# Will this change to a Trainium2 kernel pass its check?

The kernel runs 3 model parts in a row (tinyllama, hgrn, minicpm2) on the 8 cores of one Trainium2 chip. It is written with Tile and Bass and kept as a source tree under src/, which a build step joins into one file. The check builds it, runs it in the instruction-level simulator with the race detector on, and compares the outputs with a reference. The source before the change passes.

## The change

~~~diff
--- a/src/common/sems.py
+++ b/src/common/sems.py
@@ -4,7 +4,7 @@
 NAMES = (
     *("fD", "eD", "fA", "eA"),
     *("cst", "vz", "vin", "g0", "cred"),
-    *("trig", "own", "kv", "sq", "ms", "rstd", "rope", "mx", "rcp", "nm", "pv", "mixed"),
+    *("trig", "own", "kv", "sq", "ms", "rstd", "rope", "mx", "rcp", "nm", "pv", "mixed", "late"),
     *("pay", "sqd", "powd", "dgd", "th", "tw", "hid"),
     *("hx", "tf", "rec", "ts", "ownd"),
     *("tn", "ta", "m3", "a3", "p3", "sc", "trig3", "sent3", "sent4", "sentx"),
@@ -17,6 +17,7 @@
     for name in FRESH:
         setattr(s, name, tc.alloc_semaphore(name, fresh=True))
     s.ld = [tc.alloc_semaphore(f"ld{i}") for i in range(LDS)]
+    s.q = [tc.alloc_semaphore(f"q{i}") for i in range(4)]
     s.xin = [tc.alloc_semaphore(f"xin{i}") for i in range(3)]
     s.arr = [tc.alloc_semaphore(f"arr{i}", fresh=True) for i in range(RXS + 1)]
     s.free = [tc.alloc_semaphore(f"free{i}", fresh=True) for i in range(RXS + 1)]
--- a/src/common/stream.py
+++ b/src/common/stream.py
@@ -1,4 +1,4 @@
-DMAS = (4, 4, 4, 4, 4, 4, 4, 4, 4, 4, 4, 4, 4, 4, 4, 4, 4, 4)
+DMAS = (0, 4, 4, 4, 4, 8, 4, 4, 4, 4, 4, 4, 4, 4, 4, 4, 4, 4)
 def fetch(k, n, parts, *after):
     sp = k.nc.sync
     assert len(parts) == DMAS[n]
--- a/src/hgrn/plan.py
+++ b/src/hgrn/plan.py
@@ -13,7 +13,8 @@
     stream.fetch(k, 8, stream.quarters(k.m.h_gate, k.ins["hgrn_w_mgate"], 12), *after)
     stream.fetch(k, 9, stream.quarters(k.m.h_up, k.ins["hgrn_w_mup"], 12))
 def down(k, *after):
-    stream.fetch(k, 10, stream.quarters(k.m.h_down, k.ins["hgrn_w_mdown"], 4), *after)
+    w, t = k.ins["hgrn_w_mdown"], k.m.h_down
+    stream.fetch(k, 10, [(t[:, :, c : c + 384], blocks(w[:, c : c + 384], 0, 4)) for c in range(0, 1536, 384)], *after)
 def own(k, c, rx, arrived):
     q, pid = k.nc.scalar, k.pid_act
     q.wait_ge(*arrived)
--- a/src/minicpm2/plan.py
+++ b/src/minicpm2/plan.py
@@ -24,6 +24,11 @@
     stream.fetch(k, 15, quarters(k.m.m_gate, k.ins["minicpm2_w_gate"], 12), *after)
     stream.fetch(k, 16, quarters(k.m.m_up, k.ins["minicpm2_w_up"], 12))
 def down(k, *after):
-    w = k.ins["minicpm2_w_down"]
-    stream.fetch(k, 17, [(k.m.m_down[:, i], w[at : at + 128, :]) for i, at in enumerate(HIDDEN)], *after)
+    w, t = k.ins["minicpm2_w_down"], k.m.m_down
+    parts = []
+    for c in range(0, 1536, 768):
+        cols = slice(c, c + 768)
+        parts.append((t[:, 0:3, cols], blocks(w[:, cols], 0, 3)))
+        parts.append((t[:, 3, cols], w[HIDDEN[3] : HIDDEN[3] + 128, cols]))
+    stream.fetch(k, 17, parts, *after)
 
--- a/src/schedule.py
+++ b/src/schedule.py
@@ -24,6 +24,7 @@
     t_plan.o(k)
     t_plan.gate_up(k, 0)
     t_plan.gate_up(k, 1)
+    t_plan.gate_up(k, 2)
     consts.first(k)
     embed.pack(k)
     e0 = 0
@@ -43,15 +44,15 @@
             nd, na = nd + on_d, na + (not on_d)
             turned[u - 2] = (s.eD, nd) if on_d else (s.eA, na)
         if u >= 3:
-            attend.mix(k, u - 3, turned[u - 3], 2 if u >= 11 else 0)
-    for t in range(3):
-        na = project.qkv(k, t, na, e0 + 2 * t + 2)
-        if t:
-            nd = project.flip(k, t - 1, nd)
-            seen[t - 1] = nd
-    nd = project.flip(k, 2, nd)
-    seen[2] = nd
-    for u in range(15):
+            attend.mix(k, u - 3, turned[u - 3], (s.mixed, 2) if u >= 11 else (s.late, 2) if u >= 5 else None)
+    na = project.qkv(k, 0, na, e0 + 2)
+    na = project.qkv(k, 1, na, e0 + 4)
+    nd = seen[0] = project.flip(k, 0, nd)
+    project.late(k, 2, e0 + 6, lambda b: step(b // 4) if b % 4 == 3 else None)
+    nd = seen[1] = project.flip(k, 1, nd)
+    for u in range(4, 15):
+        if u == 6:
+            nd = seen[2] = project.flip(k, 2, nd)
         step(u)
         if u == 10:
             attend.collect(k, 8, 0, 192, 0, 0)
@@ -92,11 +93,10 @@
         exchange.gather(k, 2 + c, m.txp[:, c], s.sent[c])
         exchange.let_go(k, c)
         sums(c, 192, 2, 1 + c, 0)()
-    t_plan.gate_up(k, 2, exchange.arrived(k, 3))
-    t_plan.down(k, (s.kv, 34))
-    h_plan.gates(k, (s.fD, nd))
+    t_plan.down(k, (s.kv, 34), exchange.arrived(k, 1))
+    h_plan.gates(k, (s.fD, nd), exchange.arrived(k, 3))
     h_plan.o(k)
-    h_plan.gate_up(k, exchange.arrived(k, 1))
+    h_plan.gate_up(k)
     h_plan.down(k)
     def key(j):
         def run():
@@ -109,12 +109,13 @@
         steps[2:2] = [root(c, 16, 8, 2048, c)]
         steps[4:4] = [spread(c, c)]
         if c:
-            steps[7:7] = [close.step(k, 0, 4, 32, summed, y0)]
-            steps[11:11] = [sums(0, 192, 2, 3, 16), rows.step(k, 0, 512, ROWS0, lambda: (s.eD, y0[0]), 0, y0d[0], s.root0)]
+            steps += [close.step(k, 0, 4, 32, summed, y0)]
         nd = pipeline.run(nd, steps)
         u += 6
         gated = nd
         nd, na = t_feed.down(k, c, nd, na, u, 16 * c)
+        if c:
+            sums(0, 192, 2, 3, 16)()
         pool.wait_ge(s.eD, nd)
         pool.wait_ge(s.eA, na)
         exchange.scatter(k, 4 + c, m.txr[:, 0:3072].rearrange("p (s f) -> p s f", s=8), s.sentr[0])
@@ -125,34 +126,38 @@
     m_plan.values(k, (s.fA, na), exchange.arrived(k, 7))
     m_plan.o(k)
     gates.biases(k)
-    for c in range(2):
-        gates.gain(k, c, exchange.view(k, 6 + c, 384), exchange.arrived(k, 6 + c), fed)
-        h_plan.own(k, c, exchange.view(k, 6 + c, 384), exchange.arrived(k, 6 + c))
-        steps = gates.steps(k, c, rb(c))
-        steps[1:1] = [root(c, 32, 6, 1536, 2 + c)]
-        steps[3:3] = [spread(c, 2 + c)]
-        if c == 0:
-            steps[4:4] = [close.step(k, 1, 5, 32, summed, y0)]
-        else:
-            steps[5:5] = [rows.step(k, 1, 512, ROWS0, lambda: (s.eD, y0[1]), 0, y0d[1], s.root0)]
-        nd = pipeline.run(nd, steps)
-        if c == 0:
-            sums(1, 192, 2, 4, 16)()
-            for j in range(12):
-                key(j)()
-            turned = na
-    for c in range(2):
+    def mix(c):
+        nonlocal nd, na
         nd, na = h_mix.run(k, c, nd, na, (s.sentr[0], 32))
         pool.wait_ge(s.eD, nd)
         pool.wait_ge(s.eA, na)
         pool.wait_ge(s.raw[c], 16)
         exchange.scatter(k, 8 + c, m.txr[:, 2304 * c : 2304 * c + 2304].rearrange("p (s f) -> p s f", s=8), s.sentr[c])
         exchange.let_go(k, 6 + c)
-    nd0, na0 = nd, na
-    for c in range(2):
+    def gate(c, extra):
+        nonlocal nd
+        gates.gain(k, c, exchange.view(k, 6 + c, 384), exchange.arrived(k, 6 + c), fed)
+        h_plan.own(k, c, exchange.view(k, 6 + c, 384), exchange.arrived(k, 6 + c))
+        steps = gates.steps(k, c, rb(c))
+        steps[1:1] = [root(c, 32, 6, 1536, 2 + c)]
+        steps[3:3] = [spread(c, 2 + c)]
+        nd = pipeline.run(nd, [*steps, *extra])
+    def merged(c):
+        nonlocal nd
         merge.prepare(k, c)
         nd = pipeline.run(nd, [merge.mixed(k, c, 8 + c, 48, summed, 2 + c)])
         sums(c, 96, 3, 5 + c, 32)()
+    gate(0, [rows.step(k, 0, 512, ROWS0, lambda: (s.eD, y0[0]), 0, y0d[0], s.root0), close.step(k, 1, 5, 32, summed, y0)])
+    sums(1, 192, 2, 4, 16)()
+    for j in range(12):
+        key(j)()
+    turned = na
+    mix(0)
+    gate(1, [rows.step(k, 1, 512, ROWS0, lambda: (s.eD, y0[1]), 0, y0d[1], s.root0)])
+    merged(0)
+    mix(1)
+    nd0, na0 = nd, na
+    merged(1)
     merge.residual(k, nd)
     m_plan.small(k)
     m_plan.gate_up(k, (s.fA, na0), (s.eD, nd0), exchange.arrived(k, 11))
--- a/src/tinyllama/attend.py
+++ b/src/tinyllama/attend.py
@@ -50,7 +50,7 @@
     out = bank(m, 6 + h // 2)[lo : lo + 64, 128 * i : 128 * i + 128]
     nc.tensor.wait_ge(*turned)
     if taken:
-        nc.tensor.wait_ge(s.mixed, taken)
+        nc.tensor.wait_ge(*taken)
     for r in range(i + 1):
         op = nc.tensor.matmul(out, m.v[:, r, :], m.pT[:, u % 3, 128 * r : 128 * r + 128], start=r == 0, stop=r == i, skip_group_check=True)
     op.then_inc(s.pv, 1)
--- a/src/tinyllama/plan.py
+++ b/src/tinyllama/plan.py
@@ -9,7 +9,8 @@
     rows = lambda key: ins[f"tinyllama_{key}"][:, :].rearrange("(p k) n -> p k n", p=128)
     for i, key in enumerate(("w_k", "w_v")):
         k.nc.sync.dma_start(out=m.t_kv[:, i], in_=rows(key)).then_inc(k.s.kv, 16)
-    stream.fetch(k, 0, [(m.t_qkv[:, 4 * i : 4 * i + 4, 0:256], rows("w_q")[:, 4 * i : 4 * i + 4]) for i in range(4)])
+    for i in range(4):
+        k.nc.sync.dma_start(out=m.t_qkv[:, 4 * i : 4 * i + 4, 0:256], in_=rows("w_q")[:, 4 * i : 4 * i + 4]).then_inc(k.s.q[i], 16)
 def small(k):
     sp, m, ins = k.nc.sync, k.m, k.ins
     for i, key in enumerate(("cos", "sin")):
@@ -26,7 +27,10 @@
     stream.fetch(k, 2 + i, parts, *after)
 def down(k, *after):
     w, t = k.ins["tinyllama_w_down"], k.m.t_down
-    parts = [(t[:, 2 * i : 2 * i + 2], blocks(w, 256 * i, 2)) for i in range(2)]
-    parts += [(t[0:96, 4 + i], w[512 + 96 * i : 608 + 96 * i, :]) for i in range(2)]
+    parts = []
+    for c in range(4):
+        cols = slice(512 * c, 512 * c + 512)
+        parts.append((t[:, 0:4, cols], blocks(w[:, cols], 0, 4)))
+        parts.append((t[0:96, 4:6, cols], blocks(w[:, cols], 512, 2, 96)))
     stream.fetch(k, 5, parts, *after)
 
--- a/src/tinyllama/project.py
+++ b/src/tinyllama/project.py
@@ -1,31 +1,52 @@
 from concourse import mybir
-from src.common import rope, stream
+from src.common import rope
 from src.common.arena import BF16, bank
 from src.tinyllama.config import HEADS, NB
 ACTF = mybir.ActivationFunctionType
-def qkv(k, t, na, seen, between=lambda b: None):
+def qkv(k, t, na, seen):
     nc, m, s = k.nc, k.m, k.s
-    ps = bank(m, 3 + na % 3)
     nc.tensor.wait_ge(s.eD, seen)
-    nc.tensor.wait_ge(*stream.loaded(k, 0))
-    nc.tensor.wait_ge(s.kv, 34)
     if na >= 3:
         nc.tensor.wait_ge(s.eA, na - 2)
+    ps = bank(m, 3 + na % 3)
     for b in range(NB):
-        op = nc.tensor.matmul(ps[:, 0:384], m.hT[:, b, t * 128 : t * 128 + 128], m.t_qkv[:, b, :], start=b == 0, stop=b == NB - 1)
-        if b == NB - 1:
-            op.then_inc(s.fA, 1)
-        between(b)
+        if t == 0 and b % 4 == 0:
+            nc.tensor.wait_ge(s.q[b // 4], 16)
+        if t == 0 and b == 0:
+            nc.tensor.wait_ge(s.kv, 34)
+        op = _block(k, t, b, ps)
+    op.then_inc(s.fA, 1)
     nc.scalar.wait_ge(s.rstd, 2)
     nc.scalar.wait_ge(s.fA, na + 1)
+    _scale(k, t, ps).then_inc(s.eA, 1)
+    _turn(k, t, (s.eA, na + 1))
+    return na + 1
+def late(k, t, seen, between):
+    nc, m, s = k.nc, k.m, k.s
+    nc.tensor.wait_ge(s.eD, seen)
+    ps = bank(m, 7)
+    for b in range(NB):
+        op = _block(k, t, b, ps)
+        if b == NB - 1:
+            op.then_inc(s.late, 1)
+        between(b)
+    nc.scalar.wait_ge(s.late, 1)
+    _scale(k, t, ps).then_inc(s.late, 1)
+    _turn(k, t, (s.late, 2))
+def _block(k, t, b, ps):
+    m = k.m
+    return k.nc.tensor.matmul(ps[:, 0:384], m.hT[:, b, t * 128 : t * 128 + 128], m.t_qkv[:, b, :], start=b == 0, stop=b == NB - 1, skip_group_check=True)
+def _scale(k, t, ps):
+    m, act = k.m, k.nc.scalar
     flat = m.qk[:, t].rearrange("p h e -> p (h e)")
-    nc.scalar.activation(out=flat[:, 0:256], in_=ps[:, 0:256], func=ACTF.Copy, scale=m.rs[:, 3 + t : 4 + t])
-    nc.scalar.activation(out=flat[:, 256:320], in_=ps[:, 256:320], func=ACTF.Copy, scale=m.rs[:, t : t + 1])
-    nc.scalar.activation(out=m.v[:, t, :], in_=ps[:, 320:384], func=ACTF.Copy, scale=m.rs[:, t : t + 1]).then_inc(s.eA, 1)
+    act.activation(out=flat[:, 0:256], in_=ps[:, 0:256], func=ACTF.Copy, scale=m.rs[:, 3 + t : 4 + t])
+    act.activation(out=flat[:, 256:320], in_=ps[:, 256:320], func=ACTF.Copy, scale=m.rs[:, t : t + 1])
+    return act.activation(out=m.v[:, t, :], in_=ps[:, 320:384], func=ACTF.Copy, scale=m.rs[:, t : t + 1])
+def _turn(k, t, scaled):
+    nc, m, s = k.nc, k.m, k.s
     nc.vector.wait_ge(s.trig, 32)
-    nc.vector.wait_ge(s.eA, na + 1)
+    nc.vector.wait_ge(*scaled)
     rope.turn(k, m.turned[:, t], m.qk[:, t], m.trig[:, 0, t], m.trig[:, 1, t], m.rope[:, t % 2], s.rope, 3 * t)
-    return na + 1
 def flip(k, t, nd):
     nc, m, s = k.nc, k.m, k.s
     pt = bank(m, nd % 3, BF16)[:, 0:384].rearrange("p (j t) -> p j t", j=3)
~~~

## Review

The diff moves the third query-key-value projection into bank 7 and reorders the steps of src/schedule.py around it. The first question is which order the tensor, scalar and vector engines receive these steps in, and which counts the calls in src/schedule.py pass along.

~~~text
$ cat -n src/schedule.py | sed -n '1,80p'
1	from src.common import consts, exchange, norm, pipeline, rows
2	from src.hgrn import feed as h_feed
3	from src.hgrn import gates, merge
4	from src.hgrn import mix as h_mix
5	from src.hgrn import plan as h_plan
6	from src.minicpm2 import attend as m_attend
7	from src.minicpm2 import enter, keys
8	from src.minicpm2 import feed as m_feed
9	from src.minicpm2 import plan as m_plan
10	from src.minicpm2 import project as m_project
11	from src.tinyllama import attend, close, embed
12	from src.tinyllama import feed as t_feed
13	from src.tinyllama import mix as t_mix
14	from src.tinyllama import plan as t_plan
15	from src.tinyllama import project
16	ROWS0 = [192 * j + 96 * h for h in range(2) for j in range(2)]
17	ROWS1 = [96 * j for j in range(3)]
18	def attention(k):
19	    m, s, pool = k.m, k.s, k.nc.gpsimd
20	    consts.matrices(k)
21	    t_plan.x(k)
22	    t_plan.qkv(k)
23	    t_plan.small(k)
24	    t_plan.o(k)
25	    t_plan.gate_up(k, 0)
26	    t_plan.gate_up(k, 1)
27	    consts.first(k)
28	    embed.pack(k)
29	    e0 = 0
30	    nd, na = embed.run(k, e0), 0
31	    nd = consts.vectors(k, nd)
32	    seen, exped, turned = {}, {}, {}
33	    def step(u):
34	        nonlocal nd, na
35	        if u < 12:
36	            na = attend.scores(k, u, na, seen[u // 4], turned.get(u - 3))
37	            exped[u] = na
38	        if 1 <= u < 13:
39	            attend.weigh(k, u - 1, exped[u - 1])
40	        if 2 <= u < 14:
41	            on_d = u % 2 == 0
42	            attend.turn(k, u - 2, nd if on_d else na)
43	            nd, na = nd + on_d, na + (not on_d)
44	            turned[u - 2] = (s.eD, nd) if on_d else (s.eA, na)
45	        if u >= 3:
46	            attend.mix(k, u - 3, turned[u - 3], 2 if u >= 11 else 0)
47	    for t in range(3):
48	        na = project.qkv(k, t, na, e0 + 2 * t + 2)
49	        if t:
50	            nd = project.flip(k, t - 1, nd)
51	            seen[t - 1] = nd
52	    nd = project.flip(k, 2, nd)
53	    seen[2] = nd
54	    for u in range(15):
55	        step(u)
56	        if u == 10:
57	            attend.collect(k, 8, 0, 192, 0, 0)
58	            attend.collect(k, 8, 192, 256, 1, 0)
59	            pool.wait_ge(s.mixed, 1)
60	            exchange.gather(k, 0, m.txp[:, 0], s.sent[0])
61	    attend.collect(k, 12, 256, 384, 1, 64)
62	    pool.wait_ge(s.mixed, 3)
63	    exchange.gather(k, 1, m.txp[:, 1], s.sent[1])
64	    return nd, na
65	def layers(k, y0d, y1d):
66	    m, s, pool = k.m, k.s, k.nc.gpsimd
67	    nd, na = attention(k)
68	    at, y0, y1 = {}, {}, {}
69	    def sums(c, n, blocks, sqd, sent):
70	        def run():
71	            nonlocal na
72	            na = norm.sums(k, c, na, n, blocks, (s.sqd, sqd), sent)
73	            at["summed"] = na
74	        return run
75	    def root(c, got, owners, d, r):
76	        def run():
77	            nonlocal na
78	            na = norm.root(k, c, na, got, owners, d, r)
79	        return run
80	    def spread(c, r):
~~~

The order is printed: the old code projects blocks 0 to 2 and flips them before step(0), and the diff puts steps inside the third projection. From the diff's call project.flip, which bank, buffer and wait does flip use, and how does src/tinyllama/project.py pass counts?

~~~text
$ cat -n src/tinyllama/project.py | sed -n '1,45p'
1	from concourse import mybir
2	from src.common import rope, stream
3	from src.common.arena import BF16, bank
4	from src.tinyllama.config import HEADS, NB
5	ACTF = mybir.ActivationFunctionType
6	def qkv(k, t, na, seen, between=lambda b: None):
7	    nc, m, s = k.nc, k.m, k.s
8	    ps = bank(m, 3 + na % 3)
9	    nc.tensor.wait_ge(s.eD, seen)
10	    nc.tensor.wait_ge(*stream.loaded(k, 0))
11	    nc.tensor.wait_ge(s.kv, 34)
12	    if na >= 3:
13	        nc.tensor.wait_ge(s.eA, na - 2)
14	    for b in range(NB):
15	        op = nc.tensor.matmul(ps[:, 0:384], m.hT[:, b, t * 128 : t * 128 + 128], m.t_qkv[:, b, :], start=b == 0, stop=b == NB - 1)
16	        if b == NB - 1:
17	            op.then_inc(s.fA, 1)
18	        between(b)
19	    nc.scalar.wait_ge(s.rstd, 2)
20	    nc.scalar.wait_ge(s.fA, na + 1)
21	    flat = m.qk[:, t].rearrange("p h e -> p (h e)")
22	    nc.scalar.activation(out=flat[:, 0:256], in_=ps[:, 0:256], func=ACTF.Copy, scale=m.rs[:, 3 + t : 4 + t])
23	    nc.scalar.activation(out=flat[:, 256:320], in_=ps[:, 256:320], func=ACTF.Copy, scale=m.rs[:, t : t + 1])
24	    nc.scalar.activation(out=m.v[:, t, :], in_=ps[:, 320:384], func=ACTF.Copy, scale=m.rs[:, t : t + 1]).then_inc(s.eA, 1)
25	    nc.vector.wait_ge(s.trig, 32)
26	    nc.vector.wait_ge(s.eA, na + 1)
27	    rope.turn(k, m.turned[:, t], m.qk[:, t], m.trig[:, 0, t], m.trig[:, 1, t], m.rope[:, t % 2], s.rope, 3 * t)
28	    return na + 1
29	def flip(k, t, nd):
30	    nc, m, s = k.nc, k.m, k.s
31	    pt = bank(m, nd % 3, BF16)[:, 0:384].rearrange("p (j t) -> p j t", j=3)
32	    nc.tensor.wait_ge(s.rope, 3 * t + 3)
33	    nc.tensor.wait_ge(s.eD, nd - 2)
34	    for j in range(2):
35	        nc.tensor.transpose(pt[:, j, :], m.turned[:, t, 2 * j : 2 * j + 2, :].rearrange("p h e -> p (h e)"), m.ident[:])
36	    for half in range(2):
37	        op = nc.tensor.transpose(pt[64 * half : 64 * half + 64, 2, :], m.turned[:, t, HEADS, :], m.ident[:])
38	    op.then_inc(s.fD, 1)
39	    nc.vector.wait_ge(s.fD, nd + 1)
40	    nc.vector.tensor_copy(out=m.qkT[:, :, t * 128 : t * 128 + 128], in_=pt).then_inc(s.eD, 1)
41	    return nd + 1
~~~

flip takes bank nd % 3, waits s.rope at 3 * t + 3 on tensor and for s.eD at nd - 2. The diff places attend.mix and scores around late in bank 7. Which banks, counts and engines do the steps of src/tinyllama/attend.py use?

~~~text
$ cat -n src/tinyllama/attend.py | sed -n '1,80p'
1	from concourse import mybir
2	from src.common.arena import BF16, bank
3	from src.tinyllama.config import HEADS
4	ALU, ACTF, AX = mybir.AluOpType, mybir.ActivationFunctionType, mybir.AxisListType
5	def scores(k, u, na, seen, turned):
6	    nc, m, s = k.nc, k.m, k.s
7	    i, h = divmod(u, HEADS)
8	    n, lo, at = 128 * (i + 1), 64 * (h % 2), slice(128 * i, 128 * i + 128)
9	    ps = bank(m, 3 + na % 3)
10	    nc.tensor.wait_ge(s.eD, seen)
11	    nc.tensor.wait_ge(s.eA, na - 2)
12	    nc.tensor.matmul(ps[:, at], m.ident[:], m.causal[:], start=True, stop=False, skip_group_check=True)
13	    nc.tensor.matmul(ps[:, 0:n], m.qkT[lo : lo + 64, h // 2, at], m.qkT[lo : lo + 64, 2, 0:n], start=False, stop=True, skip_group_check=True).then_inc(s.fA, 1)
14	    nc.vector.wait_ge(s.fA, na + 1)
15	    nc.vector.tensor_reduce(out=m.nmx[:, u : u + 1], in_=ps[:, 0:n], axis=AX.X, op=ALU.max, negate=True).then_inc(s.mx, 1)
16	    nc.scalar.wait_ge(s.mx, u + 1)
17	    if turned:
18	        nc.scalar.wait_ge(*turned)
19	    nc.scalar.activation(out=m.e[:, u % 3, 0:n], in_=ps[:, 0:n], func=ACTF.Exp, bias=m.nmx[:, u : u + 1], accum_out=m.esum[:, u : u + 1]).then_inc(s.eA, 1)
20	    return na + 1
21	def weigh(k, u, exped):
22	    nc, m, s = k.nc, k.m, k.s
23	    n = 128 * (u // HEADS + 1)
24	    nc.vector.wait_ge(s.eA, exped)
25	    nc.vector.reciprocal(out=m.rcp[:, u : u + 1], in_=m.esum[:, u : u + 1]).then_inc(s.rcp, 1)
26	    nc.vector.wait_ge(s.rcp, u + 1)
27	    nc.vector.tensor_scalar(out=m.e[:, u % 3, 0:n], in0=m.e[:, u % 3, 0:n], scalar1=m.rcp[:, u : u + 1], scalar2=None, op0=ALU.mult).then_inc(s.nm, 1)
28	def turn(k, u, t):
29	    nc, m, s = k.nc, k.m, k.s
30	    i, on_d = u // HEADS, u % 2 == 0
31	    n = 128 * (i + 1)
32	    pt = bank(m, t % 3 + (0 if on_d else 3), BF16)[:, 0:n]
33	    nc.tensor.wait_ge(s.nm, u + 1)
34	    nc.tensor.wait_ge(s.eD if on_d else s.eA, t - 2)
35	    for r in range(i + 1):
36	        op = nc.tensor.transpose(pt[:, 128 * r : 128 * r + 128], m.e[:, u % 3, 128 * r : 128 * r + 128], m.ident[:])
37	    op.then_inc(s.fD if on_d else s.fA, 1)
38	    e = nc.vector if on_d else nc.scalar
39	    e.wait_ge(s.fD if on_d else s.fA, t + 1)
40	    if u >= 3:
41	        e.wait_ge(s.pv, u - 2)
42	    if on_d:
43	        nc.vector.tensor_copy(out=m.pT[:, u % 3, 0:n], in_=pt).then_inc(s.eD, 1)
44	    else:
45	        nc.scalar.activation(out=m.pT[:, u % 3, 0:n], in_=pt, func=ACTF.Copy).then_inc(s.eA, 1)
46	def mix(k, u, turned, taken):
47	    nc, m, s = k.nc, k.m, k.s
48	    i, h = divmod(u, HEADS)
49	    lo = 64 * (h % 2)
50	    out = bank(m, 6 + h // 2)[lo : lo + 64, 128 * i : 128 * i + 128]
51	    nc.tensor.wait_ge(*turned)
52	    if taken:
53	        nc.tensor.wait_ge(s.mixed, taken)
54	    for r in range(i + 1):
55	        op = nc.tensor.matmul(out, m.v[:, r, :], m.pT[:, u % 3, 128 * r : 128 * r + 128], start=r == 0, stop=r == i, skip_group_check=True)
56	    op.then_inc(s.pv, 1)
57	def collect(k, part, first, last, c, to):
58	    nc, m, s = k.nc, k.m, k.s
59	    nc.scalar.wait_ge(s.pv, part)
60	    acc = m.ps[:, 6 * 512 : 8 * 512].rearrange("p (j t) -> p j t", j=2)[:, :, first:last]
61	    out = m.txp[:, c].rearrange("p (j t) -> p j t", j=2)[:, :, to : to + last - first]
62	    nc.scalar.activation(out=out, in_=acc, func=ACTF.Copy).then_inc(s.mixed, 1)
~~~

Only heads 2 and 3 of attend.mix write bank 7, from step 5 on, and collect reads banks 6 and 7. Hazards so far: bank 7 reuse, the moved loads, the s.rope count, and the gate and mix order. Where does src/common/arena.py, named in both imports, place these tiles?

~~~text
$ cat -n src/common/arena.py | sed -n '1,80p'
1	from types import SimpleNamespace
2	from concourse import mybir
3	F32, BF16 = mybir.dt.float32, mybir.dt.bfloat16
4	EPS = 1e-6
5	RA, RB, RC, RD = (24576 * i for i in range(4))
6	RAT, RBT, RDT = RA + 23040, RB + 23040, RD + 15360
7	RXS, RX = 4, 6144
8	RX0 = 4 * 24576
9	TXR = RX0 + RXS * RX
10	X0 = TXR + 9216
11	H0 = X0 + 12288
12	Y0 = H0 + 15360
13	W0 = Y0 + 12288
14	E0 = W0 + 16896
15	C0 = E0 + 8448
16	Z0 = C0 + 12928
17	BYTES = Z0 + 1280
18	HT, WT = H0 + 12288, W0 + 13824
19	TABLE = {
20	    "rx": (RX0, [128, RXS, 3072], BF16),
21	    "txr": (TXR, [128, 4608], BF16),
22	    "t_qkv": (RA, [128, 16, 384], BF16),
23	    "t_o": (RA + 12288, [128, 16, 256], BF16),
24	    "t_gate": (RB, [128, 16, 704], BF16),
25	    "t_up": (RC, [128, 16, 704], BF16),
26	    "t_kv": (RD, [128, 2, 16, 64], BF16),
27	    "t_down": (RD, [128, 6, 2048], BF16),
28	    "h_yuf": (RA, [128, 3, 12, 192], BF16),
29	    "h_o": (RA + 13824, [96, 2, 1536], BF16),
30	    "h_gate": (H0, [128, 12, 512], BF16),
31	    "h_up": (Y0, [128, 12, 512], BF16),
32	    "h_down": (X0, [128, 4, 1536], BF16),
33	    "m_kraw": (RB, [128, 24, 5, 64], BF16),
34	    "m_qkv": (RB + 15360, [128, 12, 320], BF16),
35	    "kT": (RC, [128, 12, 640], BF16),
36	    "m_o": (RC + 15360, [64, 3, 1536], BF16),
37	    "m_v": (RD, [128, 24, 5, 64], BF16),
38	    "m_gate": (RA, [128, 12, 480], BF16),
39	    "m_up": (RA + 11520, [128, 12, 480], BF16),
40	    "m_down": (RB, [128, 4, 1536], BF16),
41	    "xt": (X0, [128, 3, 2048], BF16),
42	    "hT": (H0, [128, 16, 384], BF16),
43	    "junk": (Y0, [128, 2048], BF16),
44	    "qk": (Y0, [128, 3, 5, 64], F32),
45	    "turned": (Y0 + 3840, [128, 3, 5, 64], BF16),
46	    "v": (Y0 + 5760, [128, 3, 64], BF16),
47	    "qkT": (Y0 + 6144, [128, 3, 384], BF16),
48	    "e": (Y0 + 8448, [128, 3, 384], BF16),
49	    "rope": (W0, [128, 2, 4, 160], F32),
50	    "own": (W0 + 5120, [96, 4, 256], BF16),
51	    "pT": (W0 + 7168, [128, 3, 384], BF16),
52	    "hid": (W0, [128, 6, 384], BF16),
53	    "tg": (W0 + 7680, [128, 2, 192], F32),
54	    "th": (W0 + 9216, [128, 2, 192], F32),
55	    "tw": (W0 + 10752, [128, 2, 192], F32),
56	    "tu": (W0 + 12288, [128, 2, 192], F32),
57	    "x1": (W0 + 13824, [128, 2, 384], F32),
58	    "rxa": (W0 + 3072, [128, 2304], BF16),
59	    "hx": (RDT, [128, 2, 12, 192], BF16),
60	    "zf": (W0, [96, 2, 192], F32),
61	    "tf": (W0 + 1536, [96, 2, 192], F32),
62	    "keep": (W0 + 3072, [96, 2, 192], F32),
63	    "zu": (W0 + 4608, [96, 2, 192], F32),
64	    "trail": (W0 + 6144, [96, 2, 2, 192], F32),
65	    "zy": (W0 + 9216, [96, 2, 192], F32),
66	    "ty": (W0 + 10752, [96, 2, 192], F32),
67	    "ts": (RAT, [96, 2, 2, 192], BF16),
68	    "raw2": (E0, [128, 2, 3, 96], BF16),
69	    "own2": (E0 + 1152, [128, 2, 3, 96], F32),
70	    "own2g": (E0 + 3456, [128, 2, 3, 96], F32),
71	    "x2": (E0 + 5760, [128, 2, 3, 96], F32),
72	    "xs": (E0 + 8064, [128, 3, 24], F32),
73	    "ident": (C0, [128, 128], BF16),
74	    "ones": (C0 + 256, [128, 128], BF16),
75	    "causal": (C0 + 512, [128, 128], BF16),
76	    "identf": (C0 + 768, [128, 128], F32),
77	    "onesf": (C0 + 1280, [128, 128], F32),
78	    "half": (C0 + 1792, [128, 1], F32),
79	    "eps": (C0 + 1824, [128, 1], F32),
80	    "parity": (C0 + 1856, [8, 2], F32),
~~~

Printed tiles: t_gate spans RB up to RB+22528 and t_up the like in RC, with no early tenant there so far; t_kv lies under t_down in RD. How does src/common/stream.py, changed in DMAS, turn a fetch number into a semaphore and a count?

~~~text
$ cat -n src/common/stream.py | sed -n '1,40p'
1	DMAS = (4, 4, 4, 4, 4, 4, 4, 4, 4, 4, 4, 4, 4, 4, 4, 4, 4, 4)
2	def fetch(k, n, parts, *after):
3	    sp = k.nc.sync
4	    assert len(parts) == DMAS[n]
5	    for w in after:
6	        sp.wait_ge(*w)
7	    for out, in_ in parts:
8	        sp.dma_start(out=out, in_=in_).then_inc(k.s.ld[n], 16)
9	def loaded(k, n):
10	    return k.s.ld[n], 16 * DMAS[n]
11	def blocks(w, first, count, p=128):
12	    return w[first : first + count * p, :].rearrange("(k p) n -> p k n", p=p)
13	def quarters(tile, w, nb):
14	    n = nb // 4
15	    return [(tile[:, n * i : n * i + n], blocks(w, 128 * n * i, n)) for i in range(4)]
16	def halves(tile, w, nb):
17	    n = nb // 2
18	    return [(tile[:, n * i : n * i + n], blocks(w, 128 * n * i, n)) for i in range(2)]
~~~

Each fetch number has its own s.ld semaphore and loaded returns it with the count 16 * DMAS[n]. The new parts call blocks, and late uses bank 7. Which files import blocks from stream, who waits on load 0, and who else names bank 6 or 7 or their PSUM columns?

~~~text
$ grep -rnE 'bank\(m, ?[0-9a-z/ ]*[67]|bank\(k?\.?m, [b-z]|m\.ps\[|import .*(blocks|quarters)|stream import|k, 0\)|s\.ld\[|s\.rope\b' src
src/minicpm2/feed.py:29:        pt = bank(m, nd % 3, BF16)[0:24, 0 : 128 * n]
src/minicpm2/project.py:8:    ps = bank(m, nd % 3)[0:24, 0:320]
src/minicpm2/project.py:25:    rope.turn(k, m.new3[:, 0:4], m.qkv3[:, 0:4], m.trig3[:, 0], m.trig3[:, 1], m.rope3, s.rope, roped)
src/minicpm2/project.py:29:    pt = bank(m, nd % 3, BF16)[:, 0:96].rearrange("p (i t) -> p i t", i=4)
src/minicpm2/project.py:30:    nc.tensor.wait_ge(s.rope, roped)
src/minicpm2/plan.py:2:from src.common.stream import blocks, halves, quarters
src/minicpm2/attend.py:8:    ps = m.ps[0:ROWS, 6 * 512 : 6 * 512 + PAST + 1]
src/minicpm2/attend.py:21:    ps = m.ps[0:ROWS, 6 * 512 : 6 * 512 + PAST + 1]
src/minicpm2/attend.py:34:    pt = bank(m, nd % 3, BF16)[:, 0 : BLK * ROWS].rearrange("p (k r) -> p k r", k=BLK)
src/minicpm2/attend.py:45:    ps = bank(m, nd % 3)[:, 0:ROWS]
src/schedule.py:25:    t_plan.gate_up(k, 0)
src/common/arena.py:135:def bank(m, i, dtype=F32):
src/common/arena.py:136:    t = m.ps[:, i * 512 : (i + 1) * 512]
src/common/stream.py:8:        sp.dma_start(out=out, in_=in_).then_inc(k.s.ld[n], 16)
src/common/stream.py:10:    return k.s.ld[n], 16 * DMAS[n]
src/common/rows.py:5:    pt = lambda t: bank(m, t % 3, BF16)[0:96, 0:n]
src/common/consts.py:46:    pt = bank(m, nd % 3, BF16)[:, 0:64]
src/common/fold.py:3:    return bank(m, t % 3)[:, 0:f]
src/common/ffn.py:23:                op = nc.tensor.matmul(bank(m, t % 3)[0:n, 0:tok], weights[i](b), x(b), start=b == 0, stop=b == nb - 1)
src/common/ffn.py:31:            nc.vector.tensor_tensor(out=(m.tg, m.tu)[i][0:n, w, 0:tok], in0=bank(m, t % 3)[0:n, 0:tok], in1=rb[0][0:n], op=ALU.mult).then_inc(s.eD, 1)
src/common/ffn.py:51:        ps = bank(m, t % 3 + (0 if on_d else 3))[:, 0:384].rearrange("p (j t) -> p j t", j=2)
src/common/ffn.py:74:    ps = bank(m, nd % 3)[:, 0:192].rearrange("p (i m t) -> p i m t", i=2, m=4)
src/common/ffn.py:99:    ps = bank(m, nd % 3)[:, 0:288]
src/tinyllama/mix.py:9:    ps = bank(m, nd % 3)[:, 0:384].rearrange("p (j t) -> p j t", j=2)
src/tinyllama/project.py:10:    nc.tensor.wait_ge(*stream.loaded(k, 0))
src/tinyllama/project.py:27:    rope.turn(k, m.turned[:, t], m.qk[:, t], m.trig[:, 0, t], m.trig[:, 1, t], m.rope[:, t % 2], s.rope, 3 * t)
src/tinyllama/project.py:31:    pt = bank(m, nd % 3, BF16)[:, 0:384].rearrange("p (j t) -> p j t", j=3)
src/tinyllama/project.py:32:    nc.tensor.wait_ge(s.rope, 3 * t + 3)
src/tinyllama/plan.py:3:from src.common.stream import blocks
src/tinyllama/embed.py:22:            pt = bank(m, n % 3, BF16).rearrange("p (b t) -> p b t", b=8)
src/tinyllama/attend.py:32:    pt = bank(m, t % 3 + (0 if on_d else 3), BF16)[:, 0:n]
src/tinyllama/attend.py:50:    out = bank(m, 6 + h // 2)[lo : lo + 64, 128 * i : 128 * i + 128]
src/tinyllama/attend.py:60:    acc = m.ps[:, 6 * 512 : 8 * 512].rearrange("p (j t) -> p j t", j=2)[:, :, first:last]
src/hgrn/gates.py:22:    place = lambda t: bank(m, t % 3)[0:96, 0:384].rearrange("p (i t) -> p i t", i=2)
src/hgrn/plan.py:3:from src.common.stream import blocks, halves
~~~

blocks is imported in the three plan files, load 0 had one waiter, now replaced, and bank 7 is named by attend.mix and collect, plus a region of src/minicpm2/attend.py that starts at bank 6 and is PAST + 1 columns wide. Which further tiles of src/common/arena.py lie in RB, RC, RD or W0 during attention?

~~~text
$ cat -n src/common/arena.py | sed -n '81,142p'
81	    "vraw": (C0 + 1888, [64, 128], BF16),
82	    "vec": (C0 + 2144, [128, 64], F32),
83	    "g0": (C0 + 2400, [128, 16], BF16),
84	    "trig": (C0 + 2432, [128, 2, 3, 32], BF16),
85	    "ss": (C0 + 2816, [128, 4], F32),
86	    "rs": (C0 + 2848, [128, 8], F32),
87	    "nmx": (C0 + 2880, [128, 12], F32),
88	    "esum": (C0 + 2944, [128, 12], F32),
89	    "rcp": (C0 + 3008, [128, 12], F32),
90	    "txp": (C0 + 3072, [128, 2, 384], BF16),
91	    "txw": (C0 + 4608, [96, 2, 512], BF16),
92	    "txs": (C0 + 6656, [1, 2, 192], F32),
93	    "stat": (C0 + 8192, [8, 2, 192], F32),
94	    "ms": (C0 + 9728, [96, 2, 2], F32),
95	    "rtok": (C0 + 9760, [96, 2, 2], F32),
96	    "bias": (C0 + 9792, [96, 2], F32),
97	    "rb": (C0 + 9824, [128, 2, 192], F32),
98	    "sq": (C0 + 11360, [128, 384], BF16),
99	    "diag": (C0 + 12128, [96, 2, 96], F32),
100	    "xr": (RDT, [128, 8, 72], F32),
101	    "x3": (RDT + 2304, [128, 288], BF16),
102	    "h3": (RDT + 2880, [128, 288], BF16),
103	    "x4": (RDT + 3456, [128, 288], F32),
104	    "qkv3": (RDT + 4608, [24, 5, 64], F32),
105	    "rows2": (RDT + 4608, [24, 1536], BF16),
106	    "new3": (RDT + 5888, [24, 5, 64], BF16),
107	    "rope3": (RDT + 6560, [24, 4, 128], F32),
108	    "qblk": (WT, [128, 940], BF16),
109	    "pT3": (WT + 1888, [128, 5, 72], BF16),
110	    "mixT": (WT + 2624, [64, 3, 24], BF16),
111	    "pick": (WT + 2784, [24, 72], BF16),
112	    "p3": (HT, [72, 641], BF16),
113	    "tg3": (HT + 1312, [128, 96], F32),
114	    "th3": (HT + 1696, [128, 96], F32),
115	    "tw3": (HT + 2080, [128, 96], F32),
116	    "tu3": (HT + 2464, [128, 96], F32),
117	    "hid3": (HT + 2848, [128, 4, 24], BF16),
118	    "tx3": (RBT, [128, 2, 288], BF16),
119	    "vexp": (RBT + 1152, [72, 128], BF16),
120	    "sq3": (Z0, [128, 288], BF16),
121	    "y2": (Z0, [128, 288], BF16),
122	    "diag3": (Z0 + 576, [72, 72], BF16),
123	    "knew": (Z0 + 736, [128, 12], BF16),
124	    "trig3": (Z0 + 768, [24, 2, 32], BF16),
125	    "top3": (Z0 + 896, [72, 3], F32),
126	    "r3": (Z0 + 928, [24, 4], F32),
127	    "diag24": (Z0 + 960, [24, 24], F32),
128	    "rb24": (Z0 + 1056, [128, 2, 24], F32),
129	}
130	def open_all(nc, base, psum):
131	    m = SimpleNamespace(ps=psum)
132	    for name, (at, shape, dtype) in TABLE.items():
133	        setattr(m, name, nc.alloc_sbuf_tensor_at(name, shape, dtype, offset=base + at))
134	    return m
135	def bank(m, i, dtype=F32):
136	    t = m.ps[:, i * 512 : (i + 1) * 512]
137	    return t if dtype == F32 else t.bitcast(dtype)
~~~

RB and RC show no attention-time tile besides t_gate and t_up below offset 22528, so the early third load has no printed attention-time neighbour. The m.rope tile has two halves and late's block 2 takes half 0 again. How does src/common/rope.py count s.rope and on which engine?

~~~text
$ cat -n src/common/rope.py | sed -n '1,20p'
1	from concourse import mybir
2	ALU = mybir.AluOpType
3	def turn(k, out, x, cos, sin, tmp, done, at):
4	    v = k.nc.vector
5	    p, h, _ = x.shape
6	    lo, hi = x[:, :, 0:32], x[:, :, 32:64]
7	    c, s = (y.unsqueeze(1).to_broadcast([p, h, 32]) for y in (cos, sin))
8	    t = [tmp[:, i, :].rearrange("p (h n) -> p h n", h=h) for i in range(4)]
9	    for i, (a, b) in enumerate(((lo, c), (hi, s), (hi, c), (lo, s))):
10	        op = v.tensor_tensor(out=t[i], in0=a, in1=b, op=ALU.mult)
11	    op.then_inc(done, 1)
12	    v.wait_ge(done, at + 1)
13	    v.tensor_tensor(out=out[:, :, 0:32], in0=t[0], in1=t[1], op=ALU.subtract).then_inc(done, 1)
14	    v.tensor_tensor(out=out[:, :, 32:64], in0=t[2], in1=t[3], op=ALU.add).then_inc(done, 1)
~~~

The diff also interleaves gates, mixes and merges in the second half of src/schedule.py, and moves sums, close and rows steps. In what order did those steps run before the change, and which counts were passed to each?

~~~text
$ cat -n src/schedule.py | sed -n '80,159p'
80	    def spread(c, r):
81	        def run():
82	            nonlocal na
83	            na = norm.spread(k, c, na, r)
84	            at["rb", c] = na
85	        return run
86	    summed = lambda: at["summed"]
87	    rb = lambda c: lambda: at["rb", c]
88	    at["summed"] = 0
89	    for c in range(2):
90	        nd = t_mix.run(k, c, nd, exchange.view(k, c, 384), exchange.arrived(k, c), 16, summed())
91	        pool.wait_ge(s.pay, 1 + c)
92	        exchange.gather(k, 2 + c, m.txp[:, c], s.sent[c])
93	        exchange.let_go(k, c)
94	        sums(c, 192, 2, 1 + c, 0)()
95	    t_plan.gate_up(k, 2, exchange.arrived(k, 3))
96	    t_plan.down(k, (s.kv, 34))
97	    h_plan.gates(k, (s.fD, nd))
98	    h_plan.o(k)
99	    h_plan.gate_up(k, exchange.arrived(k, 1))
100	    h_plan.down(k)
101	    def key(j):
102	        def run():
103	            nonlocal na
104	            na = keys.pair(k, j, na)
105	        return run
106	    u = 0
107	    for c in range(2):
108	        steps = t_feed.hidden(k, c, u, 2 + c, rb(c))
109	        steps[2:2] = [root(c, 16, 8, 2048, c)]
110	        steps[4:4] = [spread(c, c)]
111	        if c:
112	            steps[7:7] = [close.step(k, 0, 4, 32, summed, y0)]
113	            steps[11:11] = [sums(0, 192, 2, 3, 16), rows.step(k, 0, 512, ROWS0, lambda: (s.eD, y0[0]), 0, y0d[0], s.root0)]
114	        nd = pipeline.run(nd, steps)
115	        u += 6
116	        gated = nd
117	        nd, na = t_feed.down(k, c, nd, na, u, 16 * c)
118	        pool.wait_ge(s.eD, nd)
119	        pool.wait_ge(s.eA, na)
120	        exchange.scatter(k, 4 + c, m.txr[:, 0:3072].rearrange("p (s f) -> p s f", s=8), s.sentr[0])
121	        exchange.let_go(k, 2 + c)
122	    fed = na
123	    m_plan.keys(k, (s.fD, gated))
124	    m_plan.qkv(k)
125	    m_plan.values(k, (s.fA, na), exchange.arrived(k, 7))
126	    m_plan.o(k)
127	    gates.biases(k)
128	    for c in range(2):
129	        gates.gain(k, c, exchange.view(k, 6 + c, 384), exchange.arrived(k, 6 + c), fed)
130	        h_plan.own(k, c, exchange.view(k, 6 + c, 384), exchange.arrived(k, 6 + c))
131	        steps = gates.steps(k, c, rb(c))
132	        steps[1:1] = [root(c, 32, 6, 1536, 2 + c)]
133	        steps[3:3] = [spread(c, 2 + c)]
134	        if c == 0:
135	            steps[4:4] = [close.step(k, 1, 5, 32, summed, y0)]
136	        else:
137	            steps[5:5] = [rows.step(k, 1, 512, ROWS0, lambda: (s.eD, y0[1]), 0, y0d[1], s.root0)]
138	        nd = pipeline.run(nd, steps)
139	        if c == 0:
140	            sums(1, 192, 2, 4, 16)()
141	            for j in range(12):
142	                key(j)()
143	            turned = na
144	    for c in range(2):
145	        nd, na = h_mix.run(k, c, nd, na, (s.sentr[0], 32))
146	        pool.wait_ge(s.eD, nd)
147	        pool.wait_ge(s.eA, na)
148	        pool.wait_ge(s.raw[c], 16)
149	        exchange.scatter(k, 8 + c, m.txr[:, 2304 * c : 2304 * c + 2304].rearrange("p (s f) -> p s f", s=8), s.sentr[c])
150	        exchange.let_go(k, 6 + c)
151	    nd0, na0 = nd, na
152	    for c in range(2):
153	        merge.prepare(k, c)
154	        nd = pipeline.run(nd, [merge.mixed(k, c, 8 + c, 48, summed, 2 + c)])
155	        sums(c, 96, 3, 5 + c, 32)()
156	    merge.residual(k, nd)
157	    m_plan.small(k)
158	    m_plan.gate_up(k, (s.fA, na0), (s.eD, nd0), exchange.arrived(k, 11))
159	    m_plan.down(k)
~~~

turn is wholly on vector; it reads its four temporaries in the two operations that raise its second and third s.rope counts. flip(0)'s vector copy waits for a tensor transpose behind s.rope at 3, closing half 0 before late. Which tiles and waits does h_mix.run, moved before gate(1), have?

~~~text
$ cat -n src/hgrn/mix.py | sed -n '1,80p'
1	from src.common import ffn, stream
2	from src.hgrn.config import TURNS, unit_place
3	def run(k, c, nd, na, sent):
4	    m, s = k.m, k.s
5	    weights = lambda i, b: m.h_o[:, i, 128 * b : 128 * b + 128]
6	    parts = m.txr[:, 2304 * c : 2304 * c + 2304]
7	    ready = [(s.ts, c + 1), stream.loaded(k, 7)]
8	    return ffn.down(k, nd, na, TURNS, 2, lambda i: m.ts[:, c, i, :], weights, lambda p: unit_place(parts, p), ready, sent)
~~~

The second half now runs gate(0), mix(0), gate(1), merged(0), mix(1), merged(1). In src/hgrn/gates.py, whose steps the diff calls in this order, which tiles, banks and semaphore counts do gain and steps write per chunk c?

~~~text
$ cat -n src/hgrn/gates.py | sed -n '1,80p'
1	from concourse import mybir
2	from src.common import stream
3	from src.common.arena import bank
4	from src.common.consts import VEC, column
5	from src.hgrn.config import NB
6	ALU, ACTF = mybir.AluOpType, mybir.ActivationFunctionType
7	def biases(k):
8	    at = VEC["hgrn_b_f"][0]
9	    both = k.m.vec[0:96, at : at + 2]
10	    k.nc.vector.tensor_scalar(out=k.m.bias[:], in0=both, scalar1=0.5, scalar2=0.75, op0=ALU.mult, op1=ALU.add).then_inc(k.s.rec, 1)
11	def gain(k, c, rx, arrived, read):
12	    nc, m, s = k.nc, k.m, k.s
13	    nc.vector.wait_ge(*arrived)
14	    nc.vector.wait_ge(s.fA, read)
15	    for b in range(NB):
16	        x = rx[:, b // 2, 192 * (b % 2) : 192 * (b % 2) + 192]
17	        nc.vector.tensor_scalar(out=m.hx[:, c, b, :], in0=x, scalar1=column(k, "hgrn_g_a", b), scalar2=None, op0=ALU.mult).then_inc(s.hx, 1)
18	def steps(k, c, rb):
19	    nc, m, s = k.nc, k.m, k.s
20	    v, r = nc.vector, 1 + 4 * c
21	    rms = m.rb[0:96, c].unsqueeze(1).to_broadcast([96, 2, 192])
22	    place = lambda t: bank(m, t % 3)[0:96, 0:384].rearrange("p (i t) -> p i t", i=2)
23	    first = {}
24	    def fill(q, w):
25	        def write(t):
26	            if q == 0:
27	                nc.tensor.wait_ge(*stream.loaded(k, 6))
28	            nc.tensor.wait_ge(s.eD, t - 2)
29	            for i in range(2):
30	                for b in range(NB):
31	                    if q == 0 and i == 0:
32	                        nc.tensor.wait_ge(s.hx, NB * c + b + 1)
33	                    op = nc.tensor.matmul(place(t)[:, i, :], m.h_yuf[:, w, b, 96 * i : 96 * i + 96], m.hx[:, c, b, :], start=b == 0, stop=b == NB - 1, skip_group_check=True)
34	            op.then_inc(s.fD, 1)
35	        return write
36	    def scale(q, z):
37	        def write(t):
38	            first[q] = t + 1
39	            if q == 0:
40	                v.wait_ge(s.eA, rb())
41	                v.wait_ge(s.ts, c)
42	            v.wait_ge(s.fD, t + 1)
43	            v.tensor_tensor(out=z[:], in0=place(t), in1=rms, op=ALU.mult).then_inc(s.eD, 1)
44	            if q == 0:
45	                nc.scalar.wait_ge(s.eD, t + 1)
46	                for i in range(2):
47	                    op = nc.scalar.activation(out=m.tf[:, i], in_=m.zf[:, i], func=ACTF.Tanh, scale=0.5, bias=m.bias[:, i : i + 1])
48	                op.then_inc(s.tf, 1)
49	            if q == 2:
50	                nc.scalar.wait_ge(s.eD, t + 1)
51	                nc.scalar.activation(out=m.ty[:], in_=m.zy[:], func=ACTF.Tanh, scale=0.5).then_inc(s.tf, 1)
52	                recur()
53	        return write
54	    def recur():
55	        v.wait_ge(s.tf, 2 * c + 1)
56	        v.tensor_scalar(out=m.keep[:], in0=m.tf[:], scalar1=0.5, scalar2=0.5, op0=ALU.mult, op1=ALU.add)
57	        v.tensor_scalar(out=m.zf[:], in0=m.tf[:], scalar1=-0.5, scalar2=0.5, op0=ALU.mult, op1=ALU.add).then_inc(s.rec, 1)
58	        v.wait_ge(s.rec, r + 1)
59	        v.wait_ge(s.eD, first[1])
60	        for i in range(2):
61	            op = v.scalar_tensor_tensor(out=m.zu[:, i], in0=m.zu[:, i], scalar=column(k, "hgrn_b_u", i, 96), in1=m.zf[:, i], op0=ALU.add, op1=ALU.mult)
62	        op.then_inc(s.rec, 1)
63	        v.wait_ge(s.rec, r + 2)
64	        for i in range(2):
65	            start = m.trail[:, 0, i, 191:192] if c else 0.0
66	            op = v.tensor_tensor_scan(out=m.trail[:, c, i], data0=m.keep[:, i], data1=m.zu[:, i], initial=start, op0=ALU.mult, op1=ALU.add)
67	        op.then_inc(s.rec, 1)
68	        v.wait_ge(s.tf, 2 * c + 2)
69	        v.wait_ge(s.eD, first[2])
70	        v.scalar_tensor_tensor(out=m.zy[:], in0=m.ty[:], scalar=1.0, in1=m.zy[:], op0=ALU.add, op1=ALU.mult).then_inc(s.rec, 1)
71	        v.wait_ge(s.rec, r + 4)
72	        v.scalar_tensor_tensor(out=m.ts[:, c], in0=m.zy[:], scalar=0.5, in1=m.trail[:, c], op0=ALU.mult, op1=ALU.mult).then_inc(s.ts, 1)
73	    return [(fill(q, w), scale(q, z)) for q, (w, z) in enumerate(((2, m.zf), (1, m.zu), (0, m.zy)))]
~~~

mix(c) waits for s.ts at c + 1, and gates(1) waits for s.ts at 1 before rewriting m.zf. merged(0) now precedes mix(1), while rxa overlaps keep, zu and trail in W0. Which tiles and waits do prepare and mixed in src/hgrn/merge.py have?

~~~text
$ cat -n src/hgrn/merge.py | sed -n '1,60p'
1	from concourse import mybir
2	from src.common import exchange, fold
3	from src.common.consts import column
4	ALU, ACTF = mybir.AluOpType, mybir.ActivationFunctionType
5	def prepare(k, c):
6	    v, m, s = k.nc.vector, k.m, k.s
7	    v.wait_ge(s.raw[c], 16)
8	    for j in range(3):
9	        op = v.tensor_scalar(out=m.own2[:, c, j], in0=m.raw2[:, c, j], scalar1=column(k, "hgrn_b_o", j), scalar2=None, op0=ALU.add)
10	    op.then_inc(s.ownd, 1)
11	    v.wait_ge(s.ownd, 2 * c + 1)
12	    for j in range(3):
13	        op = v.tensor_scalar(out=m.own2g[:, c, j], in0=m.own2[:, c, j], scalar1=column(k, "hgrn_g_m", j), scalar2=None, op0=ALU.mult)
14	    op.then_inc(s.ownd, 1)
15	def mixed(k, c, piece, sent, summed, pay):
16	    nc, m, s = k.nc, k.m, k.s
17	    fill = lambda t: fold.fill(k, t, exchange.view(k, piece, 288), exchange.arrived(k, piece))
18	    def drain(t):
19	        ps = fold.total(m, t, 288).rearrange("p (j t) -> p j t", j=3)
20	        nc.vector.wait_ge(s.fD, t + 1)
21	        nc.vector.wait_ge(s.ownd, 2 * c + 2)
22	        nc.vector.wait_ge(s.sent[c], sent)
23	        for j in range(3):
24	            out = m.txp[:, c, 96 * j : 96 * j + 96]
25	            op = nc.vector.scalar_tensor_tensor(out=out, in0=ps[:, j], scalar=column(k, "hgrn_g_m", j), in1=m.own2g[:, c, j], op0=ALU.mult, op1=ALU.add)
26	        op.then_inc(s.pay, 1)
27	        nc.vector.tensor_tensor(out=m.x2[:, c], in0=ps, in1=m.own2[:, c], op=ALU.add).then_inc(s.eD, 1)
28	        nc.scalar.wait_ge(s.eD, t + 1)
29	        nc.scalar.wait_ge(s.fA, summed())
30	        nc.scalar.activation(out=m.sq[:, 0:288].rearrange("p (j t) -> p j t", j=3), in_=m.x2[:, c], func=ACTF.Square).then_inc(s.sqd, 1)
31	        nc.gpsimd.wait_ge(s.pay, pay + 1)
32	        exchange.gather(k, piece + 2, m.txp[:, c, 0:288], s.sent[c])
33	        exchange.let_go(k, piece)
34	    return fill, drain
35	def closed(k, c, piece, sent, mark):
36	    nc, m, s = k.nc, k.m, k.s
37	    def fill(t):
38	        mark[c] = t + 1
39	        fold.fill(k, t, exchange.view(k, piece, 288), exchange.arrived(k, piece))
40	    def drain(t):
41	        nc.vector.wait_ge(s.fD, t + 1)
42	        nc.vector.wait_ge(s.sent[c], sent)
43	        v = lambda x: x.rearrange("p (j t) -> p j t", j=3)
44	        nc.vector.tensor_tensor(out=v(m.txp[:, c, 0:288]), in0=v(fold.total(m, t, 288)), in1=m.x2[:, c], op=ALU.add).then_inc(s.eD, 1)
45	    return fill, drain
46	def residual(k, nd):
47	    nc, m, s = k.nc, k.m, k.s
48	    nc.scalar.wait_ge(s.eD, nd)
49	    nc.scalar.activation(out=m.xs[:], in_=m.x2[:, 1, :, 72:96], func=ACTF.Copy).then_inc(s.sqd, 1)
50	    nc.gpsimd.wait_ge(s.sqd, 7)
51	    xs = m.xs[:].rearrange("p j t -> p (j t)")
52	    nc.gpsimd.remote_dma_broadcast_einops(m.xr[:], xs, s.xr, s.sentx, repeat="R p f -> S p R f")
~~~

merged(0) writes txp, x2 and sq behind s.ownd, s.sent, s.fD and summed, and mixed names no rxa, keep, zu or trail. Not read: src/common/rows.py past a grep line, src/tinyllama/close.py, ffn.down, exchange and the signature of h_plan.gates. Does the changed kernel pass its check?

## Verdict

1. The third projection moves to bank 7 and runs among steps 0 to 3; loads, hgrn steps and norm steps are reordered.
2. Bank 7: attend.py:50 gives it to heads 2 and 3. Unit 2 comes first, at step 5, which waits for s.late at 2, raised after the scalar reads. Steps 3 and 4 write bank 6. Closed.
3. m.rope half 0: rope.py:13-14 read it behind the vector wait of line 12, and turn itself does not wait for the counts these two reads raise. Before and now, flip(0)'s vector copy waits on a transpose behind s.rope at 3 (project.py:32, 39) and precedes block 2. Closed.
4. Counts: late leaves eA and fA alone, so na starts at 2; scores(0) waits for eA at 0, a value gates.py:41 also uses.
5. q weights: four semaphores replace load 0, each waited on before its quarter.
6. Loads: t_gate and t_up share RB and RC with no attention tile in arena.py; t_down keeps s.kv at 34; h_up and h_gate stay behind arrived(1) on the sync queue.
7. hgrn: gates wait for s.ts at c, mix for c + 1; merged(0) touches txp, x2 and sq; the order of the sqd counts is kept.
8. Open but weighed low: rows, close, ffn.down, the exchange counts, and the signature of h_plan.gates were not read. The risk that weighs most, bank 7, comes out ordered; the kernel likely passes.

Forecast: passes.

## The check

~~~text
tile_stack_tinyllama_hgrn_minicpm2.py: 35 modules, 1544 lines
Relative error of output 0 in the simulator: 4.099e-03
Relative error of output 1 in the simulator: 5.728e-03
Relative error of output 2 in the simulator: 5.610e-03
1 passed
~~~

## What the pass rests on

The check passed, with relative errors of at most 5.728e-03. The s.late wait in mix looks redundant: scores(4) waits for seen[1], whose vector copy follows the vector's own wait for s.late at 2. The bank choice remains. Does late fail in bank 6, where mix of unit 0 writes in step 3?

Bank 7 keeps late's result apart from mix of unit 0, which writes partitions 0 to 63, columns 0 to 127 of bank 6 in step 3, right after late's last matmul. That mix waits for turned[0], not for s.late, while the scalar engine reads columns 0 to 255 in _scale behind s.late at 1 and behind its own work of step 3. In bank 6 the tensor write and the scalar read have no order between them, so the race detector should report them.

~~~diff
--- a/src/tinyllama/project.py
+++ b/src/tinyllama/project.py
@@ -24,7 +24,7 @@
 def late(k, t, seen, between):
     nc, m, s = k.nc, k.m, k.s
     nc.tensor.wait_ge(s.eD, seen)
-    ps = bank(m, 7)
+    ps = bank(m, 6)
     for b in range(NB):
         op = _block(k, t, b, ps)
         if b == NB - 1:
~~~

The check should report a PsumBankConflict in PSUM bank 6 between the tensor matmul of attend.mix for unit 0 and the scalar activation in project._scale that reads late's result.

~~~text
tile_stack_tinyllama_hgrn_minicpm2.py: 35 modules, 1544 lines
E   concourse.bass_interp.WorkerRaceCondition: Worker process crashed during simulation: 1 (exit code 1), 2 (exit code 1), 3 (exit code 1), 4 (exit code 1), 5 (exit code 1), 6 (exit code 1), 7 (exit code 1), 8 (exit code 1)
E   Worker 1 raised bass_rust.PsumBankConflict: PSUM bank conflict (core 0): Activation READ(banks) and the earlier PE WRITE(banks) both use PSUM bank 6, partitions 0-31, and nothing orders them: the earlier instruction is PE instruction #112 and engine Activation is only synchronized with PE instructions through #111. Two engines may not access one 2048-byte PSUM bank within the same 32-partition quadrant at the same time, reads included and whether or not their bytes overlap (here partitions 0-63 on PE and 0-127 on Activation): the bank is one single-ported RAM per partition and the hardware does not arbitrate. On trn2 the NEFF runs to completion and NRT reports TRAINIUM_NC_ERROR_TYPE_PSUM_COLLISION (NRT_EXEC_COMPLETED_WITH_ERR, code 1004), a colliding read can return corrupted data and a colliding Activation or DVE write is mostly dropped; measured for every pairing of a PE write, an Activation read or write and a DVE read or write in one block, clean across quadrants and across banks. Order the two with a semaphore wait, or put them on different banks. (neuron-cc's scheduler fenc
E   Prior Instruction I-507 :  PE Matmult wait:S[eD]>=9 out=[dt.float32@banks_set+3072:[[4096, 64], [1, 128]]] in=[dt.bfloat16@timed_kernel/pT_129_set:[[1152, 128], [1, 128]], dt.bfloat16@timed_kernel/v_124_set:[[192, 128], [1, 64]]] start_tensor_calc=True stop_tensor_calc=True tile_size=(128, 64) tile_position=(0, 0)  update:S[pv]++1 layer=timed_kernel
E   Current Instruction I-509 : ACT Activation wait:S[late]>=1 out=[dt.float32@timed_kernel/qk_122_set+640:[[960, 128], [1, 256]]] in=[dt.float32@banks_set+3072:[[4096, 128], [1, 256]], 0, dt.float32@timed_kernel/rs_164_set+5:[[8, 128], [1, 1]], 0] func=ActivationFunctionType.Copy  layer=timed_kernel
E   Prior WRITE AP: PhysicalAccessPattern(ap=[[4096, 64], [1, 128]], offset=3072, dtype=dt.float32, dynamic_ap_info=None, memref='banks', memsetref='banks_set', shape_register=None, bass_ap=None)
E   Current READ AP: PhysicalAccessPattern(ap=[[4096, 128], [1, 256]], offset=3072, dtype=dt.float32, dynamic_ap_info=None, memref='banks', memsetref='banks_set', shape_register=None, bass_ap=None)
E   Prior Instruction Traceback:
E     File "test_sim_stack_tinyllama_hgrn_minicpm2.py", line 1161, in test_tile_stack_tinyllama_hgrn_minicpm2
E       _rtest()
E     File "test_sim_stack_tinyllama_hgrn_minicpm2.py", line 867, in test_tile_stack_tinyllama_hgrn_minicpm2
E       _ret = tile_stack_tinyllama_hgrn_minicpm2_kernel(tc, ins, outs)
E     File "src/main.py:20, in tile_stack_tinyllama_hgrn_minicpm2_kernel
E       schedule__layers(k, [x[:, :, :] for x in y0d], [x[:, :, :] for x in y1d])
E     File "src/schedule.py:68, in schedule__layers
E       nd, na = schedule__attention(k)
E     File "src/schedule.py:51, in schedule__attention
E       tinyllama_project__late(k, 2, e0 + 6, lambda b: step(b // 4) if b % 4 == 3 else None)
E     File "src/tinyllama/project.py:32, in tinyllama_project__late
E       between(b)
E     File "src/schedule.py:51, in <lambda>
E       tinyllama_project__late(k, 2, e0 + 6, lambda b: step(b // 4) if b % 4 == 3 else None)
E     File "src/schedule.py:47, in step
E       tinyllama_attend__mix(k, u - 3, turned[u - 3], (s.mixed, 2) if u >= 11 else (s.late, 2) if u >= 5 else None)
E     File "src/tinyllama/attend.py:55, in tinyllama_attend__mix
E       op = nc.tensor.matmul(out, m.v[:, r, :], m.pT[:, u % 3, 128 * r : 128 * r + 128], start=r == 0, stop=r == i, skip_group_check=True)
E   Current Instruction Traceback:
E     File "test_sim_stack_tinyllama_hgrn_minicpm2.py", line 1161, in test_tile_stack_tinyllama_hgrn_minicpm2
E       _rtest()
E     File "test_sim_stack_tinyllama_hgrn_minicpm2.py", line 867, in test_tile_stack_tinyllama_hgrn_minicpm2
E       _ret = tile_stack_tinyllama_hgrn_minicpm2_kernel(tc, ins, outs)
E     File "src/main.py:20, in tile_stack_tinyllama_hgrn_minicpm2_kernel
E       schedule__layers(k, [x[:, :, :] for x in y0d], [x[:, :, :] for x in y1d])
E     File "src/schedule.py:68, in schedule__layers
E       nd, na = schedule__attention(k)
E     File "src/schedule.py:51, in schedule__attention
E       tinyllama_project__late(k, 2, e0 + 6, lambda b: step(b // 4) if b % 4 == 3 else None)
E     File "src/tinyllama/project.py:34, in tinyllama_project__late
E       tinyllama_project___scale(k, t, ps).then_inc(s.late, 1)
E     File "src/tinyllama/project.py:42, in tinyllama_project___scale
E       act.activation(out=flat[:, 0:256], in_=ps[:, 0:256], func=tinyllama_project__ACTF.Copy, scale=m.rs[:, 3 + t : 4 + t])
E   (The other workers' errors are in this exception's `raised`, and on stderr.)
1 failed
~~~

## Why

The change passes with late's projection of block 2 in PSUM bank 7. In src/tinyllama/attend.py heads 2 and 3 write that bank, first at step 5, where mix waits for s.late at 2, which the last scalar read in _scale raises. With bank 6 instead, the run failed with PsumBankConflict: mix of unit 0, issued in step 3 behind eD, wrote bank 6, and nothing ordered the scalar read, behind s.late at 1, against that write. The runs do not isolate the s.late wait in mix, nor the moved loads and hgrn steps; scores(4) waits for flip(1)'s copy, which follows the vector's own wait for s.late at 2. In these runs, a bank written by tensor and read by scalar held where waits ordered the two accesses, and failed where nothing did.

Read before the verdict: src/schedule.py:1-80, src/tinyllama/project.py:1-45, src/tinyllama/attend.py:1-80, src/common/arena.py:1-80, src/common/stream.py:1-40, src/common/arena.py:81-142, src/common/rope.py:1-20, src/schedule.py:80-159, src/hgrn/mix.py:1-80, src/hgrn/gates.py:1-80, src/hgrn/merge.py:1-60.
